# Will this change to a Trainium2 kernel pass its check?

The kernel runs 3 model parts in a row (gte, moonl, ernie) on the 8 cores of one Trainium2 chip. It is written with Tile and Bass and kept as a source tree under src/, which a build step joins into one file. The check builds it, runs it in the instruction-level simulator with the race detector on, and compares the outputs with a reference. The source before the change passes.

## The change

~~~diff
--- a/src/common/arena.py
+++ b/src/common/arena.py
@@ -4,7 +4,7 @@
 CONST, CONST_END = 16 * KB, 21 * KB
 LAND, LAND_END = 21 * KB, 58 * KB
 ACTS, ACTS_END = 58 * KB, 97 * KB
-W0, W1, W2, W3, END = 97 * KB, 142 * KB, 154 * KB, 186 * KB, 223 * KB + 512
+W0, W1, W2, W3, END = 97 * KB, 125 * KB, 137 * KB, 171 * KB, 223 * KB + 512
 BANK = 512
 def place(nc, plan):
     return SimpleNamespace(**{n: nc.alloc_sbuf_tensor_at(n, list(shape), dtype, offset=off) for n, (off, shape, dtype) in plan.items()})
--- a/src/common/exchange.py
+++ b/src/common/exchange.py
@@ -14,6 +14,12 @@
         peer = get_hbm_peer(arm.pa)
         k.nc.gpsimd.remote_dma(dst, src, remote_sem=arrived, local_sem=sent, pid=peer.peer_pid, routing_id=peer.peer_routing_id,
                                dma_engine_mask=peer.peer_dma_mask)
+def to_die(k, dst, src, x, arrived, sent):
+    for arm in k.nc.gpsimd.switch_core_id(n=ARMS):
+        peer = PhysicalAddress.from_phys(logical_to_physical_core_id(arm.logical ^ x))
+        mask = get_dma_mask_from_physical(arm.pa.phys, peer.phys)
+        assert mask == 0xFFFF, (arm.logical, x, mask)
+        k.nc.gpsimd.remote_dma(dst, src, remote_sem=arrived, local_sem=sent, pid=peer.pnc, routing_id=peer.rid, dma_engine_mask=mask)
 def route_to_first(arm):
     first = PhysicalAddress.from_phys(logical_to_physical_core_id(arm.logical - arm.logical % 8))
     return first, get_dma_mask_from_physical(arm.pa.phys, first.phys)
--- a/src/common/mlp.py
+++ b/src/common/mlp.py
@@ -1,39 +1,58 @@
 from src.common.isa import ALU
+SLOTS = 4
+def bank(k, cfg, b, g, j):
+    n = SLOTS * cfg.TOK
+    return k.bank.f32(b, n, rows=(0, cfg.TILES[cfg.GROUPS[g][0]][1]), at=j * n)
+def whole(k, cfg, b, g):
+    return k.bank.f32(b, len(cfg.GROUPS[g]) * SLOTS * cfg.TOK, rows=(0, cfg.TILES[cfg.GROUPS[g][0]][1]))
 def up_pe(k, cfg, xp, wg, wu, g, g0):
     pe, s = k.nc.tensor, k.s
-    tiles = cfg.GROUPS[g]
     if g >= 2:
         pe.wait_ge(s.hd, g0 + g - 1)
-    for w, bank, sem in ((wg, g % 2, s.gt), (wu, 2 + g % 2, s.up)):
-        ps = k.bank.f32(bank, len(tiles) * 2 * cfg.TOK).rearrange("p (j s n) -> p j s n", j=len(tiles), s=2)
-        for j, m in enumerate(tiles):
+    for w, b, sem in ((wg, g % 2, s.gt), (wu, 2 + g % 2, s.up)):
+        for j, f in enumerate(cfg.GROUPS[g]):
+            first, n = cfg.TILES[f]
+            out = bank(k, cfg, b, g, j).rearrange("p (s n) -> p s n", s=SLOTS)
             for t in range(cfg.KT):
-                last = pe.matmul(ps[:, j], w[:, t, m * 128 : (m + 1) * 128], xp[:, :, t, :], start=t == 0, stop=t == cfg.KT - 1)
+                last = pe.matmul(out, w[:, t, first : first + n], xp[:, :, t, :], start=t == 0, stop=t == cfg.KT - 1)
         last.then_inc(sem, 1)
 def up_act(k, cfg, buf, g, g0):
     act, s = k.nc.scalar, k.s
-    n = len(cfg.GROUPS[g]) * 2 * cfg.TOK
+    src = whole(k, cfg, g % 2, g)
     act.wait_ge(s.gt, g0 + g + 1)
     if g >= 2:
         act.wait_ge(s.hd, g0 + g - 1)
-    act.activation(buf[:, g % 2, :n], k.bank.f32(g % 2, n), cfg.FUNC).then_inc(s.ga, 1)
+    act.activation(buf[: src.shape[0], g % 2, : src.shape[1]], src, cfg.FUNC).then_inc(s.ga, 1)
 def up_dve(k, cfg, buf, hid, g, g0):
     dve, s = k.nc.vector, k.s
-    tiles = cfg.GROUPS[g]
-    n = len(tiles) * 2 * cfg.TOK
+    src, tiles = whole(k, cfg, 2 + g % 2, g), cfg.GROUPS[g]
     dve.wait_ge(s.up, g0 + g + 1)
     dve.wait_ge(s.ga, g0 + g + 1)
-    out = hid[:, tiles[0] : tiles[-1] + 1, :].rearrange("p m n -> p (m n)")
-    dve.tensor_tensor(out, buf[:, g % 2, :n], k.bank.f32(2 + g % 2, n), op=ALU.mult).then_inc(s.hd, 1)
-def down_pe(k, cfg, hid, wd, slot, bank, g0):
+    out = hid[: src.shape[0], tiles[0] : tiles[-1] + 1, :].rearrange("p m n -> p (m n)")
+    dve.tensor_tensor(out, buf[: src.shape[0], g % 2, : src.shape[1]], src, op=ALU.mult).then_inc(s.hd, 1)
+def down_pe(k, cfg, hid, wd, slot, g0):
     pe, s = k.nc.tensor, k.s
-    ps = k.bank.f32(bank, cfg.KT * cfg.TOK)
+    ps = k.bank.f32(4 + slot, cfg.KT * cfg.TOK)
     for g, tiles in enumerate(cfg.GROUPS):
-        if slot:
+        if slot == 1:
             pe.wait_ge(s.hd, g0 + g + 1)
         for f in tiles:
+            n = cfg.TILES[f][1]
             for m in range(cfg.KT):
-                last = pe.matmul(ps[:, m * cfg.TOK : (m + 1) * cfg.TOK], wd[:, f, m * 128 : (m + 1) * 128],
-                                 hid[:, f, slot * cfg.TOK : (slot + 1) * cfg.TOK], start=f == 0 and m == 0, stop=f == cfg.FT - 1 and m == cfg.KT - 1)
+                last = pe.matmul(ps[:, m * cfg.TOK : (m + 1) * cfg.TOK], wd[:n, f, m * 128 : (m + 1) * 128], hid[:n, f, slot * cfg.TOK : (slot + 1) * cfg.TOK],
+                                 start=f == 0 and m == 0, stop=f == len(cfg.TILES) - 1 and m == cfg.KT - 1)
     last.then_inc(s.dn, 1)
+def parts_act(k, cfg, part, d0, p0):
+    act, s = k.nc.scalar, k.s
+    for x in range(1, SLOTS):
+        act.wait_ge(s.dn, d0 + x)
+        act.copy(part[:, x - 1], k.bank.f32(4 + x, cfg.KT * cfg.TOK)).then_inc(s.pt, 1)
+def sum_dve(k, x, recv, u, arrived, u0):
+    dve, s = k.nc.vector, k.s
+    dve.wait_ge(arrived, 16 * (SLOTS - 1))
+    for j in range(SLOTS - 1):
+        if j:
+            dve.wait_ge(s.su, u0 + j)
+        dve.tensor_tensor(u, u if j else x, recv[:, j], op=ALU.add).then_inc(s.su, 1)
+    dve.wait_ge(s.su, u0 + SLOTS - 1)
 
--- a/src/common/shards.py
+++ b/src/common/shards.py
@@ -1,5 +1,6 @@
 PAIR = ("core_a", "core_b")
 HALF = "hbm"
+DIE = ("core_b", "hbm")
 CORE = ("core_a", "core_b", "hbm")
 def spec():
     out = {}
@@ -7,9 +8,9 @@
         out[f"gte_w_{n}"] = (None, PAIR)
         out[f"gte_b_{n}"] = (PAIR,)
     for layer in ("gte", "moonl"):
-        out[f"{layer}_w_gate"] = (None, HALF)
-        out[f"{layer}_w_up"] = (None, HALF)
-        out[f"{layer}_w_down"] = (HALF, None)
+        out[f"{layer}_w_gate"] = (None, DIE)
+        out[f"{layer}_w_up"] = (None, DIE)
+        out[f"{layer}_w_down"] = (DIE, None)
     for n in ("q", "k", "v"):
         out[f"ernie_w_{n}"] = (None, HALF)
     out["ernie_w_o"] = (HALF, None)
--- a/src/ernie/keys.py
+++ b/src/ernie/keys.py
@@ -7,6 +7,8 @@
     pe, e, s = k.nc.tensor, k.e, k.s
     if g == 0:
         landed(k, pe, "kc")
+    if g == 4:
+        pe.wait_ge(s.pt, 6)
     if g >= 2:
         pe.wait_ge(s.kev_a if g % 2 else s.kev_d, g // 2)
     for x, n in enumerate(GROUPS[g]):
--- a/src/ernie/loads.py
+++ b/src/ernie/loads.py
@@ -9,14 +9,15 @@
     return cache(k, "kc", k.e.kc, "ernie_k_past")
 def values(k):
     return cache(k, "vc", k.e.vc, "ernie_v_past")
-def proj(k):
+def small(k):
     e = k.e
-    small = pieces("ewk", e.ewk[:], by_row(k, "ernie_w_k"), 8) + pieces("ewv", e.ewv[:], by_row(k, "ernie_w_v"), 8)
-    return small + pieces("ewq", e.ewq[:], by_row(k, "ernie_w_q"), 2)
+    return pieces("ewk", e.ewk[:], by_row(k, "ernie_w_k"), 8) + pieces("ewv", e.ewv[:], by_row(k, "ernie_w_v"), 8) + pieces("ewd", e.ewd[:], by_row(k, "ernie_w_down"), 3)
+def queries(k):
+    return pieces("ewq", k.e.ewq[:], by_row(k, "ernie_w_q"), 2)
 def out_w(k):
     return pieces("ewo", k.e.ewo[:], by_row(k, "ernie_w_o"), 2)
-def mlp_w(k):
-    e = k.e
-    up = pieces("ewg", e.ewg[:], by_row(k, "ernie_w_gate"), 4) + pieces("ewu", e.ewu[:], by_row(k, "ernie_w_up"), 4)
-    return up + pieces("ewd", e.ewd[:], by_row(k, "ernie_w_down"), 3)
+def gate_w(k):
+    return pieces("ewg", k.e.ewg[:], by_row(k, "ernie_w_gate"), 4)
+def up_w(k):
+    return pieces("ewu", k.e.ewu[:], by_row(k, "ernie_w_up"), 4)
 
--- a/src/ernie/plan.py
+++ b/src/ernie/plan.py
@@ -1,12 +1,13 @@
-from src.common.arena import ACTS_END, END, KB, W0, W1, W3, stack
+from src.common.arena import END, KB, W0, W1, W2, W3, stack
 from src.common.isa import BF, F32, P
 from src.moonl import plan as moonl
 LATER = moonl.KEEP["latA"][0]
 KEEP = {**stack(LATER, LATER + 2 * KB, ("h2R", (24, 1024), BF)), **stack(LATER + 2 * KB, LATER + 5 * KB, ("parts", (P, 8, 192), BF)), **stack(LATER + 5 * KB, LATER + 6 * KB, ("x2A", (P, 8, 24), F32))}
-CACHE = stack(W3, END, ("kc", (P, 6, 11, 128), BF), ("vc", (P, 6, 11, 128), BF))
-TURNED = stack(moonl.ACT_END, ACTS_END, ("kT", (P, 66, 128), BF))
-PROJ = {**stack(W1, W1 + 16 * KB, ("ewq", (P, 8, 1024), BF)), **stack(W1 + 38 * KB, W3, ("ewk", (P, 8, 128), BF), ("ewv", (P, 8, 128), BF))}
-MLP = stack(W0, W1, ("ewo", (P, 8, 1024), BF), ("ewg", (P, 8, 384), BF), ("ewu", (P, 8, 384), BF), ("ewd", (P, 3, 1024), BF))
+CACHE = stack(W3, W3 + 34 * KB, ("kc", (P, 6, 11, 128), BF), ("vc", (P, 6, 11, 128), BF))
+TURNED = stack(W0, W1, ("kT", (P, 66, 128), BF), ("ewg", (P, 8, 384), BF))
+PROJ = stack(W3 + 34 * KB, END, ("ewq", (P, 8, 1024), BF))
+SMALL = stack(W2 + 22 * KB + 512, W3, ("ewk", (P, 8, 128), BF), ("ewv", (P, 8, 128), BF), ("ewd", (P, 3, 1024), BF))
+MLP = stack(W2, W3, ("ewo", (P, 8, 1024), BF), ("ewu", (P, 8, 384), BF))
 PARTNER = stack(moonl.BASE, moonl.ACT["x2"][0], ("x6", (P, 2, 8, 3), BF), ("xoR", (P, 8, 3), F32))
 ACTS = stack(
     moonl.ACT["x2"][0], moonl.ACT["mact"][0],
@@ -16,5 +17,5 @@
     ("eact", (P, 72), F32), ("ehid", (P, 3, 24), BF), ("epart", (P, 192), BF), ("yT", (P, 8, 24), BF),
 )
 ROWS = {**stack(moonl.ACT["mhid"][0], moonl.ACT["mpart"][0], ("erows", (24, 1024), BF)), **stack(moonl.ACT["mact"][0] + 2 * KB, moonl.ACT["mhid"][0], ("hrow", (3, 1024), BF))}
-PLAN = {**KEEP, **CACHE, **TURNED, **PROJ, **MLP, **PARTNER, **ACTS, **ROWS}
+PLAN = {**KEEP, **CACHE, **TURNED, **PROJ, **SMALL, **MLP, **PARTNER, **ACTS, **ROWS}
 
--- a/src/gte/config.py
+++ b/src/gte/config.py
@@ -4,11 +4,12 @@
 KT = D // 128
 TOK = 80
 HALF_TOK = 40
-FT = 12
-GROUPS = [(0, 1, 2), (3, 4, 5), (6, 7, 8), (9, 10, 11)]
+FF = 768
+HIDDEN = [(128 * f, 128) for f in range(6)]
+GROUPS = [(f,) for f in range(6)]
 FUNC = ACT.Gelu_apprx_tanh
 EPS = 1e-5
 SCALE = 0.125
 TILES = ((0, 1, 2), (3, 4), (5, 6, 7))
-CFG = SimpleNamespace(KT=KT, TOK=TOK, FT=FT, GROUPS=GROUPS, FUNC=FUNC)
+CFG = SimpleNamespace(KT=KT, TOK=TOK, TILES=HIDDEN, GROUPS=GROUPS, FUNC=FUNC)
 
--- a/src/gte/loads.py
+++ b/src/gte/loads.py
@@ -17,9 +17,9 @@
     out += [load("gwo", g.woB[64 * x : 64 * x + 64], wo[128:192, x::2]) for x in range(2)]
     return out
 def gate_w(k):
-    return pieces("gwg", k.g.wg[:], by_row(k, "gte_w_gate"), 1)
+    return pieces("gwg", k.g.wg[:], by_row(k, "gte_w_gate"), 3)
 def up_w(k):
-    return pieces("gwu", k.g.wu[:], by_row(k, "gte_w_up"), 1)
+    return pieces("gwu", k.g.wu[:], by_row(k, "gte_w_up"), 3)
 def down_w(k):
     return pieces("gwd", k.g.wd[:], by_row(k, "gte_w_down"), 2)
 
--- a/src/gte/mlp.py
+++ b/src/gte/mlp.py
@@ -1,7 +1,6 @@
 from src.common import exchange, mlp, norms, warm
 from src.common.consts import col
 from src.common.exchange import GOT
-from src.common.isa import ALU
 from src.common.stream import landed
 from src.gte.config import CFG
 from src.gte.oproj import sums
@@ -12,39 +11,37 @@
     pe.wait_ge(s.no, 1)
     pe.wait_ge(s.nz, 2)
     pe.wait_ge(s.nr, 1)
-    pe.wait_ge(s.xx1, GOT)
+    pe.wait_ge(s.xx1, 3 * GOT)
     landed(k, pe, "gwg")
     landed(k, pe, "gwu")
-    for j in range(4):
+    for j in range(6):
         mlp.up_pe(k, CFG, g.x1T[:], g.wg, g.wu, j, 0)
     landed(k, pe, "gwd")
-    mlp.down_pe(k, CFG, g.hid, g.wd, 1, 4, 0)
-    mlp.down_pe(k, CFG, g.hid, g.wd, 0, 5, 0)
-    norms.ln_pe(k, 1, 0, g.zb[:], g.sq[:], sums(k, 6), 7)
-    warm.keep(k, 6, 7)
+    for slot in (1, 2, 3, 0):
+        mlp.down_pe(k, CFG, g.hid, g.wd, slot, 0)
+    norms.ln_pe(k, 1, 0, g.zb[:], g.sq[:], sums(k, 0), 1)
+    warm.keep(k, 6, 1)
 def act(k):
     act, g, s = k.nc.scalar, k.g, k.s
     act.preload_act_table(CFG.FUNC)
-    for j in range(4):
+    for j in range(6):
         mlp.up_act(k, CFG, g.act, j, 0)
     act.preload_act_table_set(norms.TABLES)
-    act.wait_ge(s.dn, 1)
-    act.copy(g.part[:], k.bank.f32(4, 480)).then_inc(s.pt, 1)
-    norms.ln_act(k, 1, 0, g.c[:], g.sq[:], g.rs[:], sums(k, 6), k.c.eps[:, 0:1])
+    mlp.parts_act(k, CFG, g.part, 0, 0)
+    norms.ln_act(k, 1, 0, g.c[:], g.sq[:], g.rs[:], sums(k, 0), k.c.eps[:, 0:1])
 def dve(k):
     dve, g, s = k.nc.vector, k.g, k.s
-    for j in range(4):
+    for j in range(6):
         mlp.up_dve(k, CFG, g.act, g.hid, j, 0)
     dve.wait_ge(s.no, 2)
-    dve.wait_ge(s.xp1, GOT)
-    dve.tensor_tensor(g.u[:], g.x1[:].rearrange("p t n -> p (t n)"), g.psum[:], op=ALU.add).then_inc(s.su, 1)
-    dve.wait_ge(s.su, 1)
-    dve.wait_ge(s.dn, 2)
-    norms.ln_dve_sum(k, 1, tiles(k.bank.f32(5, 480)), tiles(g.u[:]), g.zb[:], g.z[:])
-    norms.ln_dve(k, 1, 0, g.z[:], g.c[:], g.xg[:], g.rs[:], sums(k, 6), col(k, "gte_b_m"), (g.y0T[:],))
+    mlp.sum_dve(k, g.x1[:].rearrange("p t n -> p (t n)"), g.psum, g.u[:], s.xp1, 0)
+    dve.wait_ge(s.dn, 4)
+    norms.ln_dve_sum(k, 1, tiles(k.bank.f32(4, 480)), tiles(g.u[:]), g.zb[:], g.z[:])
+    norms.ln_dve(k, 1, 0, g.z[:], g.c[:], g.xg[:], g.rs[:], sums(k, 0), col(k, "gte_b_m"), (g.y0T[:],))
 def pool(k):
     g, s = k.g, k.s
-    k.nc.gpsimd.wait_ge(s.pt, 1)
-    exchange.to_partner(k, g.psum[:], g.part[:], s.xp1, s.s_part)
+    for x in range(1, 4):
+        k.nc.gpsimd.wait_ge(s.pt, x)
+        exchange.to_die(k, g.psum[:, x - 1], g.part[:, x - 1], x, s.xp1, s.s_part)
     norms.ln_pool(k, 1, 0, g.c[:], g.xg[:], col(k, "gte_g_m"))
 
--- a/src/gte/oproj.py
+++ b/src/gte/oproj.py
@@ -51,5 +51,6 @@
     g, s = k.g, k.s
     norms.ln_pool(k, 0, 0, g.c[:], g.xg[:], col(k, "gte_g_a"))
     k.nc.gpsimd.wait_ge(s.no, 1)
-    exchange.to_partner(k, g.x1T[:, 1], g.x1T[:, 0], s.xx1, s.s_x1)
+    for x in range(1, 4):
+        exchange.to_die(k, g.x1T[:, x], g.x1T[:, 0], x, s.xx1, s.s_x1)
 
--- a/src/gte/plan.py
+++ b/src/gte/plan.py
@@ -1,9 +1,8 @@
 from src.common.arena import ACTS, ACTS_END, KB, LAND, W0, W1, W2, W3, stack
 from src.common.isa import BF, F32, P
 KEEP = stack(LAND, LAND + 16 * KB, ("land0", (80, 8, 768), BF), ("recv", (40, 8, 192), BF))
-MLP = stack(W0, W1, ("wg", (P, 6, 1536), BF), ("wu", (P, 6, 1536), BF))
+MLP = stack(W0, W1, ("wg", (P, 6, 768), BF), ("wu", (P, 6, 768), BF), ("wd", (P, 6, 768), BF))
 WO = stack(W1, W2, ("woA", (P, 4, 768), BF), ("woB", (P, 2, 768), BF))
-WD = stack(W3 - 18 * KB, W3, ("wd", (P, 12, 768), BF))
 IN = stack(
     W2, W3,
     ("x", (P, 5, 768), BF), ("cs", (P, 2, 5, 32), BF), ("cs4", (P, 5, 2, 128), BF), ("wq", (P, 6, 192), BF), ("wk", (P, 6, 192), BF), ("wv", (P, 6, 192), BF),
@@ -18,8 +17,8 @@
 ACT = stack(
     ACTS + 1920, ACTS_END - 3 * KB,
     ("y0T", (P, 6, 80), BF), ("rows", (80, 768), BF), ("zb", (P, 6, 80), BF), ("z", (P, 6, 80), F32), ("c", (P, 6, 80), F32), ("xg", (P, 6, 80), F32), ("sq", (P, 6, 80), BF),
-    ("rs", (P, 80), F32), ("x1", (P, 6, 80), F32), ("x1T", (P, 2, 6, 80), BF), ("act", (P, 2, 480), F32), ("hid", (P, 12, 160), BF), ("part", (P, 480), BF),
-    ("psum", (P, 480), BF), ("u", (P, 480), F32), ("mT", (P, 6, 80), BF),
+    ("rs", (P, 80), F32), ("x1", (P, 6, 80), F32), ("x1T", (P, 4, 6, 80), BF), ("act", (P, 2, 320), F32), ("hid", (P, 6, 320), BF), ("part", (P, 3, 480), BF),
+    ("psum", (P, 3, 480), BF), ("u", (P, 480), F32), ("mT", (P, 6, 80), BF),
 )
-PLAN = {**KEEP, **MLP, **WO, **WD, **IN, **ATT, **OWN, **ACT}
+PLAN = {**KEEP, **MLP, **WO, **IN, **ATT, **OWN, **ACT}
 
--- a/src/moonl/config.py
+++ b/src/moonl/config.py
@@ -1,10 +1,12 @@
 from types import SimpleNamespace
 from src.common.isa import ACT
-KT, TOK, FT = 8, 64, 11
-GROUPS = [(0, 1, 2, 3), (4, 5, 6, 7), (8, 9, 10)]
+KT, TOK = 8, 64
+FF = 704
+HIDDEN = [(128 * f, 128) for f in range(5)] + [(640, 64)]
+GROUPS = [(0, 1), (2, 3), (4,), (5,)]
 FUNC = ACT.Silu
 EPS = 1e-6
 SCALE = 0.132680694
 BLOCKS = 4
-CFG = SimpleNamespace(KT=KT, TOK=TOK, FT=FT, GROUPS=GROUPS, FUNC=FUNC)
+CFG = SimpleNamespace(KT=KT, TOK=TOK, TILES=HIDDEN, GROUPS=GROUPS, FUNC=FUNC)
 
--- a/src/moonl/loads.py
+++ b/src/moonl/loads.py
@@ -13,11 +13,9 @@
 def out_w(k):
     wo = k.ins["moonl_w_o"][:, :].rearrange("(h r x) d -> h x r d", h=2, r=8)
     return [x for pair in zip(*(pieces("mwo", k.m.mwo[64 * h : 64 * h + 64], wo[h], 4) for h in range(2))) for x in pair]
-def gate_w(k):
-    return pieces("mwg", k.m.mwg[:], by_row(k, "moonl_w_gate"), 1)
-def up_w(k):
-    return pieces("mwu", k.m.mwu[:], by_row(k, "moonl_w_up"), 1)
+def gate_up_w(k):
+    return pieces("mwg", k.m.mwg[:], by_row(k, "moonl_w_gate"), 2) + pieces("mwu", k.m.mwu[:], by_row(k, "moonl_w_up"), 2)
 def down_w(k):
-    m, src = k.m, by_row(k, "moonl_w_down")
-    return pieces("mwd", m.mwd[:, 0:4], src[:, 0:4], 2) + pieces("mwd", m.mwd[:, 4:11], src[:, 4:11], 2)
+    m, src = k.m, k.ins["moonl_w_down"]
+    return pieces("mwd", m.mwd[:, 0:5], src[0:640, :].rearrange("(t p) n -> p t n", p=128), 2) + [load("mwd", m.mwd[0:64, 5], src[640:704, :])]
 
--- a/src/moonl/mlp.py
+++ b/src/moonl/mlp.py
@@ -6,46 +6,44 @@
 def pe(k, between):
     pe, m, s = k.nc.tensor, k.m, k.s
     pe.wait_ge(s.no, 5)
-    pe.wait_ge(s.xx2, GOT)
+    pe.wait_ge(s.xx2, 3 * GOT)
     landed(k, pe, "mwg")
     landed(k, pe, "mwu")
-    for g in range(3):
-        mlp.up_pe(k, CFG, m.h2[:], m.mwg, m.mwu, g, 4)
+    for g in range(4):
+        mlp.up_pe(k, CFG, m.h2[:], m.mwg, m.mwu, g, 6)
     between(0)
     landed(k, pe, "mwd")
-    mlp.down_pe(k, CFG, m.mhid, m.mwd, 1, 4, 4)
+    for slot in (1, 2, 3, 0):
+        if slot == 2:
+            pe.wait_ge(s.kev_a, 2)
+            pe.wait_ge(s.kev_d, 2)
+        mlp.down_pe(k, CFG, m.mhid, m.mwd, slot, 6)
     between(1)
-    mlp.down_pe(k, CFG, m.mhid, m.mwd, 0, 5, 4)
-    between(2)
 def act(k, between):
     act, m, s = k.nc.scalar, k.m, k.s
     act.preload_act_table(CFG.FUNC)
-    for g in range(3):
-        mlp.up_act(k, CFG, m.mact, g, 4)
+    for g in range(4):
+        mlp.up_act(k, CFG, m.mact, g, 6)
     between(0)
     act.preload_act_table_set(norms.TABLES)
-    act.wait_ge(s.dn, 3)
-    act.copy(m.mpart[:], k.bank.f32(4, 512)).then_inc(s.pt, 1)
+    mlp.parts_act(k, CFG, m.mpart, 4, 3)
     between(1)
-    between(2)
 def dve(k, between):
     dve, m, s = k.nc.vector, k.m, k.s
     x6 = k.e.x6
-    for g in range(3):
-        mlp.up_dve(k, CFG, m.mact, m.mhid, g, 4)
+    for g in range(4):
+        mlp.up_dve(k, CFG, m.mact, m.mhid, g, 6)
     between(0)
+    mlp.sum_dve(k, m.x2[:].rearrange("p t n -> p (t n)"), m.mrecv, m.mu[:], s.xp2, 3)
+    dve.wait_ge(s.dn, 8)
+    first = lambda ap: ap.rearrange("p (t n) -> p t n", t=8)[:, :, 0:3]
+    dve.tensor_tensor(x6[:, 0], first(k.bank.f32(4, 512)), first(m.mu[:]), op=ALU.add).then_inc(s.y3, 1)
     between(1)
-    dve.wait_ge(s.xp2, GOT)
-    dve.tensor_tensor(m.mu[:], m.x2[:].rearrange("p t n -> p (t n)"), m.mrecv[:], op=ALU.add).then_inc(s.su, 1)
-    dve.wait_ge(s.su, 2)
-    dve.wait_ge(s.dn, 4)
-    first = lambda ap: ap.rearrange("p (t n) -> p t n", t=8)[:, :, 0:3]
-    dve.tensor_tensor(x6[:, 0], first(k.bank.f32(5, 512)), first(m.mu[:]), op=ALU.add).then_inc(s.y3, 1)
-    between(2)
-    dve.tensor_tensor(m.y1T[:].rearrange("p t n -> p (t n)"), k.bank.f32(5, 512), m.mu[:], op=ALU.add).then_inc(s.y1, 1)
+    dve.tensor_tensor(m.y1T[:].rearrange("p t n -> p (t n)"), k.bank.f32(4, 512), m.mu[:], op=ALU.add).then_inc(s.y1, 1)
 def pool(k):
-    k.nc.gpsimd.wait_ge(k.s.pt, 2)
-    exchange.to_partner(k, k.m.mrecv[:], k.m.mpart[:], k.s.xp2, k.s.s_mpart)
+    for x in range(1, 4):
+        k.nc.gpsimd.wait_ge(k.s.pt, 3 + x)
+        exchange.to_die(k, k.m.mrecv[:, x - 1], k.m.mpart[:, x - 1], x, k.s.xp2, k.s.s_mpart)
     k.nc.gpsimd.wait_ge(k.s.y3, 1)
     exchange.to_partner(k, k.e.x6[:, 1], k.e.x6[:, 0], k.s.xy, k.s.s_y)
 
--- a/src/moonl/oproj.py
+++ b/src/moonl/oproj.py
@@ -42,5 +42,6 @@
     rms_dve(k, 2, 1, m.xg2[:], m.rs2[:], m.h2[:, 0])
 def pool(k):
     k.nc.gpsimd.wait_ge(k.s.no, 5)
-    exchange.to_partner(k, k.m.h2[:, 1], k.m.h2[:, 0], k.s.xx2, k.s.s_h2)
+    for x in range(1, 4):
+        exchange.to_die(k, k.m.h2[:, x], k.m.h2[:, 0], x, k.s.xx2, k.s.s_h2)
 
--- a/src/moonl/plan.py
+++ b/src/moonl/plan.py
@@ -1,9 +1,9 @@
-from src.common.arena import ACTS, ACTS_END, END, KB, LAND, LAND_END, W0, W1, W2, W3, stack
+from src.common.arena import ACTS, ACTS_END, END, KB, LAND, LAND_END, W1, W2, W3, stack
 from src.common.isa import BF, F32, P
 KEEP = stack(LAND + 16 * KB, LAND_END, ("land1", (64, 8, 1024), BF), ("latA", (P, 8, 2, 64), BF), ("krA", (96, 8, 64), BF), ("qA", (96, 8, 128), BF))
-MLP = stack(W0, W1, ("mwg", (P, 8, 1408), BF), ("mwu", (P, 8, 1408), BF))
-OUT = stack(W1, W3, ("mwo", (P, 8, 1024), BF), ("mwd", (P, 11, 1024), BF))
-IN = stack(W3, END, ("wq9", (P, 9, 12, 128), BF), ("wkv", (P, 8, 288), BF), ("lift", (P, 2, 2, 128), BF), ("tab", (64, 2, 16), BF), ("tab8", (64, 2, 8, 16), BF))
+MLP = {**stack(W1, W2, ("mwd", (P, 6, 1024), BF)), **stack(W2, W3, ("mwg", (P, 8, 704), BF), ("mwu", (P, 8, 704), BF))}
+OUT = stack(W3 + 34 * KB, END, ("mwo", (P, 8, 1024), BF))
+IN = stack(W3, W3 + 34 * KB, ("wq9", (P, 9, 12, 128), BF), ("wkv", (P, 8, 288), BF), ("lift", (P, 2, 2, 128), BF), ("tab", (64, 2, 16), BF), ("tab8", (64, 2, 8, 16), BF))
 BASE = ACTS + 1920 + 960 + 1536
 ATT = stack(
     BASE, ACTS_END,
@@ -14,11 +14,11 @@
 )
 ACT = stack(
     BASE, ACTS_END,
-    ("mixR", (64, 8, 128), BF), ("x2", (P, 8, 64), F32), ("xg2", (P, 8, 64), F32), ("rs2", (P, 64), F32), ("h2", (P, 2, 8, 64), BF),
-    ("mact", (P, 2, 512), F32), ("mhid", (P, 11, 128), BF), ("mpart", (P, 512), BF), ("mrecv", (P, 512), BF), ("y1T", (P, 8, 64), BF),
+    ("mixR", (64, 8, 128), BF), ("x2", (P, 8, 64), F32), ("xg2", (P, 8, 64), F32), ("rs2", (P, 64), F32), ("h2", (P, 4, 8, 64), BF),
+    ("mact", (P, 2, 512), F32), ("mhid", (P, 6, 256), BF), ("mpart", (P, 3, 512), BF), ("mrecv", (P, 3, 512), BF), ("y1T", (P, 8, 64), BF),
 )
 LATE = {**stack(ACT["xg2"][0], ACT["rs2"][0], ("mu", (P, 512), F32)), **stack(ACT["mact"][0], ACT["mhid"][0], ("mrows", (64, 1024), BF)),
-        **stack(ACT["mpart"][0], ACT["y1T"][0], ("sq2", (P, 8, 64), BF), ("mixT", (P, 8, 64), BF))}
+        **stack(ACT["mpart"][0], ACT["mrecv"][0], ("sq2", (P, 8, 64), BF)), **stack(ACT["mrecv"][0], ACT["y1T"][0], ("mixT", (P, 8, 64), BF))}
 ACT_END = ACT["y1T"][0] + 1024
 PLAN = {**KEEP, **MLP, **OUT, **IN, **ATT, **ACT, **LATE}
 
--- a/src/moonl/proj.py
+++ b/src/moonl/proj.py
@@ -64,7 +64,7 @@
     rotate(dve, s.rq, 0, (m.qr[:, 0], m.qr[:, 1]), halves[:, :, 0], halves[:, :, 1], cos, sin, [m.mt[:, j] for j in range(4)])
 def pool(k):
     pool, m, s = k.nc.gpsimd, k.m, k.s
-    for sem, sends in ((s.s_mix, 2), (s.s_x1, 1), (s.s_part, 1)):
+    for sem, sends in ((s.s_mix, 2), (s.s_x1, 3), (s.s_part, 3)):
         pool.wait_ge(sem, sends * SENT)
     pool.wait_ge(s.lx, 1)
     exchange.to_all(k, m.krA[64:96], m.krT[64:96, :], s.xk, s.s_lat, "repeat", "R p f -> S p R f")
--- a/src/schedule.py
+++ b/src/schedule.py
@@ -29,16 +29,15 @@
 from src.moonl import rows as m_rows
 def loads(k):
     s, gate = k.s, stream.gate
-    gwu, gwd, mwu, mwd, kc = g_loads.up_w(k), g_loads.down_w(k), m_loads.up_w(k), m_loads.down_w(k), e_loads.keys(k)
-    items = g_loads.own(k) + m_loads.queries(k) + gwu[:4]
-    items += [gate(s.s_mix, 2 * SENT)] + gwu[4:] + gwd[:4]
-    items += [gate(s.s_x1, SENT)] + gwd[4:] + m_loads.latent(k) + m_loads.out_w(k) + mwd[:2]
-    items += [gate(s.s_part, SENT), gate(s.up, 4)] + m_loads.gate_w(k) + mwu[:2]
-    items += [gate(s.s_lat, 4 * SENT)] + mwu[2:] + mwd[2:] + [gate(s.vp, 4)] + kc[:2]
-    items += [gate(s.s_mmix, SENT)] + kc[2:]
-    items += [gate(s.s_h2, SENT)] + e_loads.values(k) + e_loads.proj(k)
-    items += [gate(s.s_mpart, SENT)] + e_loads.out_w(k)
-    items += [gate(s.s_y, SENT)] + e_loads.mlp_w(k)
+    mwo, values = m_loads.out_w(k), e_loads.values(k)
+    items = g_loads.own(k) + g_loads.up_w(k) + g_loads.down_w(k) + m_loads.queries(k)
+    items += [gate(s.s_mix, 2 * SENT)] + m_loads.latent(k) + mwo[:2]
+    items += [gate(s.s_x1, 3 * SENT)] + mwo[2:] + m_loads.gate_up_w(k)
+    items += [gate(s.s_part, 3 * SENT)] + m_loads.down_w(k) + e_loads.small(k) + [gate(s.dn, 4)] + e_loads.gate_w(k)
+    items += [gate(s.s_lat, 4 * SENT), gate(s.vp, 4)] + e_loads.keys(k) + values[:2]
+    items += [gate(s.s_mmix, SENT)] + values[2:]
+    items += [gate(s.s_h2, 3 * SENT)] + e_loads.queries(k)
+    items += [gate(s.up, 10)] + e_loads.out_w(k) + e_loads.up_w(k)
     return items
 def sp(k):
     nc, s = k.nc, k.s
@@ -77,7 +76,8 @@
     m_rows.pool(k)
     e_oproj.pool(k)
     e_mlp.pool(k)
-    nc.gpsimd.wait_ge(s.sent, 7 * SENT)
+    for sem, sends in ((s.s_mpart, 3), (s.s_y, 1), (s.sent, 7)):
+        nc.gpsimd.wait_ge(sem, sends * SENT)
 def pe(k):
     k.pid_pe = k.nc.tensor.partition_id()
     k.nc.tensor.wait_ge(k.s.ones, 1)
@@ -95,7 +95,7 @@
     m_lift.pe(k)
     m_attn.pe(k, k.ma)
     m_oproj.pe(k)
-    m_mlp.pe(k, lambda g: [e_keys.pe(k, n) for n in range(3 * g, 3 * g + 3)])
+    m_mlp.pe(k, lambda x: [e_keys.pe(k, n) for n in (range(4), range(4, 9))[x]])
     e_qkv.pe(k)
     e_attn.pe(k)
     m_rows.pe(k)
@@ -116,7 +116,7 @@
     m_lift.act(k)
     attention.act(k, k.ma)
     m_oproj.act(k)
-    m_mlp.act(k, lambda g: [e_keys.take(k, n) for n in range(3 * g, 3 * g + 3) if n % 2])
+    m_mlp.act(k, lambda x: [e_keys.take(k, n) for n in ((1, 3), (5, 7))[x]])
     e_qkv.act(k)
     e_attn.act(k)
     e_oproj.act(k)
@@ -136,7 +136,7 @@
     m_lift.dve(k)
     attention.dve(k, k.ma)
     m_oproj.dve(k)
-    m_mlp.dve(k, lambda g: [e_keys.take(k, n) for n in range(3 * g, 3 * g + 3) if n % 2 == 0])
+    m_mlp.dve(k, lambda x: [e_keys.take(k, n) for n in ((0, 2), (4, 6, 8))[x]])
     e_qkv.dve(k)
     e_attn.dve(k)
     m_rows.dve(k)
~~~

## Review

The diff reorders the loads in src/schedule.py around stream.gate, changes piece counts and moves tiles between W0 and END. Which lines define gate, pieces, load, landed and by_row?

~~~text
$ grep -rnE 'gate\(|pieces\(|def |landed\(|by_row' src/common
src/common/params.py:2:def pe(k):
src/common/params.py:11:def dve(k):
src/common/isa.py:5:def cast(ap, inner):
src/common/isa.py:7:def spread(ap, at, count):
src/common/warm.py:2:def keep(k, n, bank):
src/common/arena.py:9:def place(nc, plan):
src/common/arena.py:11:def stack(start, end, *items):
src/common/arena.py:22:    def __init__(self, nc):
src/common/arena.py:24:    def f32(self, bank, cols, rows=(0, P), at=0):
src/common/arena.py:26:    def bf(self, bank, cols, rows=(0, P), at=0):
src/common/stream.py:3:def load(name, dst, src):
src/common/stream.py:5:def gate(sem, count):
src/common/stream.py:7:def places(items):
src/common/stream.py:12:def issue(k, items, i=0, window=WINDOW):
src/common/stream.py:23:def landed(k, engine, name):
src/common/stream.py:26:def pieces(name, dst, src, tiles):
src/common/stream.py:29:def by_row(k, name):
src/common/mlp.py:2:def up_pe(k, cfg, xp, wg, wu, g, g0):
src/common/mlp.py:13:def up_act(k, cfg, buf, g, g0):
src/common/mlp.py:20:def up_dve(k, cfg, buf, hid, g, g0):
src/common/mlp.py:28:def down_pe(k, cfg, hid, wd, slot, bank, g0):
src/common/consts.py:14:def tables(nc):
src/common/consts.py:24:def col(k, name):
src/common/consts.py:27:def act_loads(k):
src/common/consts.py:36:def pool_loads(k):
src/common/consts.py:44:def pool(k):
src/common/rope.py:2:def rotate(engine, sem, n, out, lo, hi, cos, sin, t):
src/common/attention.py:2:def pe(k, a):
src/common/attention.py:4:    def score(n):
src/common/attention.py:8:    def mix(n):
src/common/attention.py:33:def pool(k, a):
src/common/attention.py:41:def act(k, a):
src/common/attention.py:51:def dve(k, a):
src/common/attention.py:53:    def maxima(n):
src/common/attention.py:58:    def normal(h):
src/common/exchange.py:7:def to_all(k, dst, src, arrived, sent, kind, pattern, **sizes):
src/common/exchange.py:9:def hello(k):
src/common/exchange.py:12:def to_partner(k, dst, src, arrived, sent):
src/common/exchange.py:17:def route_to_first(arm):
src/common/exchange.py:20:def to_first(k, slots, src, arrived):
(52 lines in all)
~~~

The grep showed gate, places, issue, landed, pieces and by_row all in src/common/stream.py, at lines 3 to 29. How does issue order the loads: is a gate blocking in queue order, and is a semaphore lane reused?

~~~text
$ cat -n src/common/stream.py | sed -n '1,35p'
1	from src.common.sems import RING
2	WINDOW = 4
3	def load(name, dst, src):
4	    return (name, dst, src)
5	def gate(sem, count):
6	    return (None, sem, count)
7	def places(items):
8	    at = {}
9	    for i, (name, _, _) in enumerate(x for x in items if x[0]):
10	        at.setdefault(name, []).append(i)
11	    return at
12	def issue(k, items, i=0, window=WINDOW):
13	    sp, ring = k.nc.sync, k.s.ring
14	    for name, a, b in items:
15	        if name is None:
16	            sp.wait_ge(a, b)
17	            continue
18	        for j in (i - RING, i - window):
19	            if j >= 0 and (j == i - window or window < RING):
20	                sp.wait_ge(ring[j % RING], 16 * (j // RING + 1))
21	        sp.dma_start(a, b).then_inc(ring[i % RING], 16)
22	        i += 1
23	def landed(k, engine, name):
24	    for i in k.at[name][-RING:]:
25	        engine.wait_ge(k.s.ring[i % RING], 16 * (i // RING + 1))
26	def pieces(name, dst, src, tiles):
27	    n = dst.shape[1]
28	    return [load(name, dst[:, t : min(t + tiles, n)], src[:, t : min(t + tiles, n)]) for t in range(0, n, tiles)]
29	def by_row(k, name):
30	    return k.ins[name][:, :].rearrange("(t p) n -> p t n", p=128)
~~~

The lines showed that issue holds the sync queue at each gate, throttles by the load window places earlier (four by default), and waits on ring lanes; landed waits for the last RING loads of a name. RING is imported from src/common/sems.py and the order is set in src/schedule.py. What gates and engine orders do lines 28 to 107 of the schedule hold?

~~~text
$ cat -n src/schedule.py | sed -n '28,107p'
28	from src.moonl import reorder as m_reorder
29	from src.moonl import rows as m_rows
30	def loads(k):
31	    s, gate = k.s, stream.gate
32	    gwu, gwd, mwu, mwd, kc = g_loads.up_w(k), g_loads.down_w(k), m_loads.up_w(k), m_loads.down_w(k), e_loads.keys(k)
33	    items = g_loads.own(k) + m_loads.queries(k) + gwu[:4]
34	    items += [gate(s.s_mix, 2 * SENT)] + gwu[4:] + gwd[:4]
35	    items += [gate(s.s_x1, SENT)] + gwd[4:] + m_loads.latent(k) + m_loads.out_w(k) + mwd[:2]
36	    items += [gate(s.s_part, SENT), gate(s.up, 4)] + m_loads.gate_w(k) + mwu[:2]
37	    items += [gate(s.s_lat, 4 * SENT)] + mwu[2:] + mwd[2:] + [gate(s.vp, 4)] + kc[:2]
38	    items += [gate(s.s_mmix, SENT)] + kc[2:]
39	    items += [gate(s.s_h2, SENT)] + e_loads.values(k) + e_loads.proj(k)
40	    items += [gate(s.s_mpart, SENT)] + e_loads.out_w(k)
41	    items += [gate(s.s_y, SENT)] + e_loads.mlp_w(k)
42	    return items
43	def sp(k):
44	    nc, s = k.nc, k.s
45	    first = g_loads.inputs(k) + g_loads.out_w(k) + g_loads.gate_w(k)
46	    stream.issue(k, first, window=sems.RING)
47	    k.pid = nc.sync.partition_id()
48	    rest = loads(k)
49	    k.at = stream.places(first + rest)
50	    stream.issue(k, rest, len(first))
51	    for arrived, n, done in ((s.l0, 2, s.done0), (s.l1, 4, s.done1)):
52	        nc.sync.wait_ge(s.rw, n)
53	        nc.sync.wait_ge(arrived, FIRST_GOT)
54	        nc.sync.nop().then_inc(done, 1)
55	def pool(k):
56	    nc, s = k.nc, k.s
57	    consts.pool(k)
58	    g_qkv.pool_zeros(k)
59	    g_turn.pool(k)
60	    g_qkv.pool(k)
61	    exchange.hello(k)
62	    consts.pool_loads(k)
63	    attention.pool(k, k.ga)
64	    g_attn.pool(k)
65	    g_oproj.pool(k)
66	    m_reorder.pool(k)
67	    g_mlp.pool(k)
68	    m_inp.pool(k)
69	    m_proj.pool(k)
70	    m_lift.pool(k)
71	    g_rows.pool(k)
72	    attention.pool(k, k.ma)
73	    e_mlp.clear(k)
74	    m_attn.pool(k)
75	    m_oproj.pool(k)
76	    m_mlp.pool(k)
77	    m_rows.pool(k)
78	    e_oproj.pool(k)
79	    e_mlp.pool(k)
80	    nc.gpsimd.wait_ge(s.sent, 7 * SENT)
81	def pe(k):
82	    k.pid_pe = k.nc.tensor.partition_id()
83	    k.nc.tensor.wait_ge(k.s.ones, 1)
84	    warm.keep(k, 4, 7)
85	    g_turn.pe(k)
86	    g_qkv.pe(k)
87	    g_attn.pe(k, k.ga)
88	    g_turn.pe_own(k)
89	    params.pe(k)
90	    g_oproj.pe(k)
91	    g_mlp.pe(k)
92	    m_inp.pe(k)
93	    m_proj.pe(k)
94	    g_rows.pe(k)
95	    m_lift.pe(k)
96	    m_attn.pe(k, k.ma)
97	    m_oproj.pe(k)
98	    m_mlp.pe(k, lambda g: [e_keys.pe(k, n) for n in range(3 * g, 3 * g + 3)])
99	    e_qkv.pe(k)
100	    e_attn.pe(k)
101	    m_rows.pe(k)
102	    e_oproj.pe(k)
103	    e_mlp.pe(k)
104	    e_mlp.finish_pe(k)
105	def act(k):
106	    consts.act_loads(k)
107	    k.nc.scalar.preload_act_table_set("natural_log_exp_and_others")
~~~

Lines 12 to 25 of src/common/stream.py gave the throttle; the diff changes many waits on counted semaphores. Which lines of src/ wait on or increment the semaphores, so that each gate of the new load order can be tied to its producer?

~~~text
$ grep -rnE 'RING|s\.(gt|up|ga|hd|dn|pt|su|vp|s_[a-z0-9]+|xx1|xx2|xp1|xp2|kev_a|kev_d|sent)\b' src
src/gte/mlp.py:15:    pe.wait_ge(s.xx1, GOT)
src/gte/mlp.py:31:    act.wait_ge(s.dn, 1)
src/gte/mlp.py:32:    act.copy(g.part[:], k.bank.f32(4, 480)).then_inc(s.pt, 1)
src/gte/mlp.py:39:    dve.wait_ge(s.xp1, GOT)
src/gte/mlp.py:40:    dve.tensor_tensor(g.u[:], g.x1[:].rearrange("p t n -> p (t n)"), g.psum[:], op=ALU.add).then_inc(s.su, 1)
src/gte/mlp.py:41:    dve.wait_ge(s.su, 1)
src/gte/mlp.py:42:    dve.wait_ge(s.dn, 2)
src/gte/mlp.py:47:    k.nc.gpsimd.wait_ge(s.pt, 1)
src/gte/mlp.py:48:    exchange.to_partner(k, g.psum[:], g.part[:], s.xp1, s.s_part)
src/gte/attn.py:47:        exchange.to_all(k, k.g.recv[24 * part : 24 + 16 * part], k.g.mix[64 * part : 64 * part + 64, 0:x], k.s.xa, k.s.s_mix, "rearrange",
src/gte/qkv.py:41:        last.then_inc(s.vp, 1)
src/gte/qkv.py:52:        act.wait_ge(s.vp, i + 1)
src/gte/oproj.py:54:    exchange.to_partner(k, g.x1T[:, 1], g.x1T[:, 0], s.xx1, s.s_x1)
src/ernie/attn.py:11:    pe.wait_ge(s.kev_d, 5)
src/ernie/attn.py:12:    pe.wait_ge(s.kev_a, 4)
src/ernie/oproj.py:57:    exchange.to_partner(k, e.xoR[:], e.xoS[:], s.xo, s.sent)
src/ernie/oproj.py:59:    exchange.to_all(k, e.h2R[:], e.hrow[:], s.xh, s.sent, "repeat", "R i n -> S (R i) n")
src/ernie/keys.py:11:        pe.wait_ge(s.kev_a if g % 2 else s.kev_d, g // 2)
src/ernie/keys.py:17:    engine, copy, sem = (k.nc.scalar, k.nc.scalar.copy, s.kev_a) if g % 2 else (k.nc.vector, k.nc.vector.tensor_copy, s.kev_d)
src/ernie/keys.py:19:        engine.wait_ge(s.s_mmix, SENT)
src/moonl/proj.py:67:    for sem, sends in ((s.s_mix, 2), (s.s_x1, 1), (s.s_part, 1)):
src/moonl/proj.py:70:    exchange.to_all(k, m.krA[64:96], m.krT[64:96, :], s.xk, s.s_lat, "repeat", "R p f -> S p R f")
src/moonl/proj.py:72:    exchange.to_all(k, m.latA[:].rearrange("p r t n -> p r (t n)"), m.latT[:].rearrange("p t n -> p (t n)"), s.xl, s.s_lat, "repeat", "R p f -> S p R f")
src/moonl/proj.py:74:    exchange.to_all(k, m.qA[0:64], m.qn[:], s.xn, s.s_lat, "rearrange", "R (h d) S n -> S d R (h n)", h=2)
src/moonl/proj.py:76:    exchange.to_all(k, m.qA[64:96], m.qr[:].rearrange("p x h n -> p x (h n)"), s.xr, s.s_lat, "rearrange", "R (S d) x c -> S (x d) R c", d=16)
src/moonl/mlp.py:9:    pe.wait_ge(s.xx2, GOT)
src/moonl/mlp.py:27:    act.wait_ge(s.dn, 3)
src/moonl/mlp.py:28:    act.copy(m.mpart[:], k.bank.f32(4, 512)).then_inc(s.pt, 1)
src/moonl/mlp.py:38:    dve.wait_ge(s.xp2, GOT)
src/moonl/mlp.py:39:    dve.tensor_tensor(m.mu[:], m.x2[:].rearrange("p t n -> p (t n)"), m.mrecv[:], op=ALU.add).then_inc(s.su, 1)
src/moonl/mlp.py:40:    dve.wait_ge(s.su, 2)
src/moonl/mlp.py:41:    dve.wait_ge(s.dn, 4)
src/moonl/mlp.py:47:    k.nc.gpsimd.wait_ge(k.s.pt, 2)
src/moonl/mlp.py:48:    exchange.to_partner(k, k.m.mrecv[:], k.m.mpart[:], k.s.xp2, k.s.s_mpart)
src/moonl/mlp.py:50:    exchange.to_partner(k, k.e.x6[:, 1], k.e.x6[:, 0], k.s.xy, k.s.s_y)
src/moonl/attn.py:46:    k.nc.gpsimd.wait_ge(k.s.s_lat, 4 * SENT)
src/moonl/attn.py:48:    exchange.to_all(k, m.mixR[:], m.mix[:], k.s.xm, k.s.s_mmix, "rearrange", "R (S i) b n -> S (b i) R n", i=16)
src/moonl/lift.py:22:    last.then_inc(s.vp, 1)
src/moonl/lift.py:39:    dve.wait_ge(s.vp, 4)
src/moonl/oproj.py:45:    exchange.to_partner(k, k.m.h2[:, 1], k.m.h2[:, 0], k.s.xx2, k.s.s_h2)
(72 lines in all)
~~~

The schedule lines showed every old gate in sync order, and the capped grep tied most gates to producers but did not show src/ernie/mlp.py or RING. The new down_pe uses banks 4 to 7: which code in src/ names a PSUM bank or calls k.bank?

~~~text
$ grep -rnE 'bank\.(f32|bf)|BANK|sums\(|RING =|\.keep\(' src
src/gte/turn.py:15:    return k.bank.bf(6 + j, 640)
src/gte/turn.py:26:        warm.keep(k, WARM[n], 5)
src/gte/turn.py:29:        last = pe.transpose(k.bank.bf(4, 2, at=2 * part), k.c.b_rows[:, 128 * part : 128 * part + 128], k.c.id[:2, :2])
src/gte/turn.py:41:        last = pe.transpose(k.bank.bf(1, 480)[:, 80 * t : 80 * t + 80], g.xo[:, t * 128 : t * 128 + 128], k.c.id[:80, :80])
src/gte/turn.py:63:    nc.vector.tensor_copy(c.qkb[:], k.bank.bf(4, 4)).then_inc(s.par, 1)
src/gte/turn.py:73:    k.nc.scalar.copy(k.g.xoT[:].rearrange("p t n -> p (t n)"), k.bank.bf(1, 480)).then_inc(k.s.own, 1)
src/gte/mlp.py:23:    norms.ln_pe(k, 1, 0, g.zb[:], g.sq[:], sums(k, 6), 7)
src/gte/mlp.py:24:    warm.keep(k, 6, 7)
src/gte/mlp.py:32:    act.copy(g.part[:], k.bank.f32(4, 480)).then_inc(s.pt, 1)
src/gte/mlp.py:33:    norms.ln_act(k, 1, 0, g.c[:], g.sq[:], g.rs[:], sums(k, 6), k.c.eps[:, 0:1])
src/gte/mlp.py:43:    norms.ln_dve_sum(k, 1, tiles(k.bank.f32(5, 480)), tiles(g.u[:]), g.zb[:], g.z[:])
src/gte/mlp.py:44:    norms.ln_dve(k, 1, 0, g.z[:], g.c[:], g.xg[:], g.rs[:], sums(k, 6), col(k, "gte_b_m"), (g.y0T[:],))
src/gte/attn.py:16:        return k.bank.f32(2 * (n % 2), 640, rows=(0, 64 if n == 7 else 128))
src/gte/attn.py:18:        return k.bank.f32(4 + (5 * h + i) % 2, 320)
src/gte/attn.py:29:        return k.bank.f32(6 + h % 2, 195).rearrange("p (x d) -> p x d", d=65)
src/gte/rows.py:6:        last = pe.transpose(k.bank.bf(7, 768, rows=(0, 80))[:, t * 128 : t * 128 + 128], g.y0T[:, t, :], k.c.id[:])
src/gte/rows.py:11:    dve.tensor_copy(g.rows[:], k.bank.bf(7, 768, rows=(0, 80))).then_inc(s.rw, 1)
src/gte/qkv.py:4:BANKS = ((4, 5), (6, 7), (0, 1))
src/gte/qkv.py:5:VBANKS = ((2, (0, 1)), (3, (2, 3)), (4, (4,)))
src/gte/qkv.py:7:    return k.bank.f32(BANKS[b][part], 320)
src/gte/qkv.py:9:    bank, tiles = VBANKS[i]
src/gte/qkv.py:10:    return k.bank.f32(bank, 192 * len(tiles)).rearrange("p (t n) -> p t n", n=192)
src/gte/qkv.py:34:    for i, (_, tiles) in enumerate(VBANKS):
src/gte/qkv.py:51:    for i, (_, tiles) in enumerate(VBANKS):
src/gte/oproj.py:6:    return k.bank.f32(0, 480).rearrange("p (t n) -> p t n", t=6)
src/gte/oproj.py:7:def sums(k, bank):
src/gte/oproj.py:8:    return k.bank.f32(bank, 80), k.bank.f32(bank, 80, at=80)
src/gte/oproj.py:13:    warm.keep(k, 6, 5)
src/gte/oproj.py:22:    warm.keep(k, 2, 5)
src/gte/oproj.py:29:    norms.ln_pe(k, 0, 0, g.zb[:], g.sq[:], sums(k, 1), 5)
src/gte/oproj.py:30:    warm.keep(k, 7, 5)
src/gte/oproj.py:32:    return k.bank.bf(2, 480).rearrange("p (t n) -> p t n", t=6)
src/gte/oproj.py:43:    norms.ln_act(k, 0, 0, g.c[:], g.sq[:], g.rs[:], sums(k, 1), k.c.eps[:, 0:1])
src/gte/oproj.py:49:    norms.ln_dve(k, 0, 0, g.z[:], g.c[:], g.xg[:], g.rs[:], sums(k, 1), col(k, "gte_b_a"), (g.x1T[:, 0], g.x1[:]))
src/ernie/mlp.py:12:        out = k.bank.f32(bank, 72).rearrange("p (f n) -> p f n", f=FT)
src/ernie/mlp.py:18:    y = k.bank.f32(6, 192).rearrange("p (t n) -> p t n", t=8)
src/ernie/mlp.py:27:    act.activation(e.eact[:], k.bank.f32(4, 72), ACT.Silu).then_inc(s.eh, 1)
src/ernie/mlp.py:29:    act.copy(e.epart[:], k.bank.f32(6, 192)).then_inc(s.ed, 1)
src/ernie/mlp.py:34:    dve.tensor_tensor(e.ehid[:].rearrange("p f n -> p (f n)"), e.eact[:], k.bank.f32(5, 72), op=ALU.mult).then_inc(s.eh, 1)
src/ernie/mlp.py:53:        last = pe.matmul(k.bank.f32(7, 192), k.c.id[:], e.parts[:, r, :], start=r == 0, stop=r == 7)
(124 lines in all)
~~~

The schedule diff moves the key groups between the MLP matmuls. Which banks do the groups of src/ernie/keys.py write, who empties them, and on which counts?

~~~text
$ cat -n src/ernie/keys.py | sed -n '1,30p'
1	from src.common.exchange import SENT
2	from src.common.stream import landed
3	GROUPS = [list(range(g, min(g + 8, 66))) for g in range(0, 66, 8)]
4	def bank(k, g):
5	    return k.bank.bf(6 + g % 2, 128 * len(GROUPS[g]))
6	def pe(k, g):
7	    pe, e, s = k.nc.tensor, k.e, k.s
8	    if g == 0:
9	        landed(k, pe, "kc")
10	    if g >= 2:
11	        pe.wait_ge(s.kev_a if g % 2 else s.kev_d, g // 2)
12	    for x, n in enumerate(GROUPS[g]):
13	        last = pe.transpose(bank(k, g)[:, 128 * x : 128 * x + 128], e.kc[:, n // 11, n % 11, :], k.c.id[:])
14	    last.then_inc(s.kp, 1)
15	def take(k, g):
16	    s = k.s
17	    engine, copy, sem = (k.nc.scalar, k.nc.scalar.copy, s.kev_a) if g % 2 else (k.nc.vector, k.nc.vector.tensor_copy, s.kev_d)
18	    if g < 2:
19	        engine.wait_ge(s.s_mmix, SENT)
20	    engine.wait_ge(s.kp, g + 1)
21	    first = GROUPS[g][0]
22	    copy(k.e.kT[:, first : first + len(GROUPS[g])].rearrange("p t n -> p (t n)"), bank(k, g)).then_inc(sem, 1)
~~~

The hunk of src/common/arena.py moves W1, W2 and W3, and the plan hunks place their tiles in the new regions. Which tiles of the first layer lie in W2 to END and in the activation area, at what sizes?

~~~text
$ cat -n src/gte/plan.py | sed -n '1,30p'
1	from src.common.arena import ACTS, ACTS_END, KB, LAND, W0, W1, W2, W3, stack
2	from src.common.isa import BF, F32, P
3	KEEP = stack(LAND, LAND + 16 * KB, ("land0", (80, 8, 768), BF), ("recv", (40, 8, 192), BF))
4	MLP = stack(W0, W1, ("wg", (P, 6, 1536), BF), ("wu", (P, 6, 1536), BF))
5	WO = stack(W1, W2, ("woA", (P, 4, 768), BF), ("woB", (P, 2, 768), BF))
6	WD = stack(W3 - 18 * KB, W3, ("wd", (P, 12, 768), BF))
7	IN = stack(
8	    W2, W3,
9	    ("x", (P, 5, 768), BF), ("cs", (P, 2, 5, 32), BF), ("cs4", (P, 5, 2, 128), BF), ("wq", (P, 6, 192), BF), ("wk", (P, 6, 192), BF), ("wv", (P, 6, 192), BF),
10	    ("wqh", (P, 6, 2, 128), BF), ("wkh", (P, 6, 2, 128), BF), ("bv", (1, 192), BF), ("xT", (P, 6, 640), BF),
11	)
12	ATT = stack(
13	    ACTS, ACTS_END,
14	    ("mix", (P, 3, 192), BF), ("cosT", (P, 640), BF), ("sinT", (P, 640), BF), ("raw", (P, 3, 2, 320), BF), ("q", (P, 2, 320), BF), ("qm", (P, 640), BF), ("kk", (P, 2, 640), BF), ("t", (P, 2, 2, 320), BF),
15	    ("v", (P, 5, 3, 65), BF), ("pT", (P, 2, 5, 384), BF), ("diag", (P, 8, 128), BF), ("mx", (P, 8), F32), ("rc", (P, 2, 3), F32),
16	)
17	OWN = stack(ACTS_END - 3 * KB, ACTS_END, ("xo", (80, 768), BF), ("xoT", (P, 6, 80), BF))
18	ACT = stack(
19	    ACTS + 1920, ACTS_END - 3 * KB,
20	    ("y0T", (P, 6, 80), BF), ("rows", (80, 768), BF), ("zb", (P, 6, 80), BF), ("z", (P, 6, 80), F32), ("c", (P, 6, 80), F32), ("xg", (P, 6, 80), F32), ("sq", (P, 6, 80), BF),
21	    ("rs", (P, 80), F32), ("x1", (P, 6, 80), F32), ("x1T", (P, 2, 6, 80), BF), ("act", (P, 2, 480), F32), ("hid", (P, 12, 160), BF), ("part", (P, 480), BF),
22	    ("psum", (P, 480), BF), ("u", (P, 480), F32), ("mT", (P, 6, 80), BF),
23	)
24	PLAN = {**KEEP, **MLP, **WO, **WD, **IN, **ATT, **OWN, **ACT}
~~~

Groups use banks 6 and 7, and group 4 waits for s.pt 6; the first-layer inputs sum to 32000 bytes and fit W2 to W3. The diff moves the late reads to bank 4 and the second norm's sums to bank 0 of src/gte/mlp.py. Which banks do the moonl stages after them write?

~~~text
$ grep -rnE 'bank\.(f32|bf)|BANKS|sums\(|\.keep\(|bank\(|ln_pe|rms_pe|y1, |nz|s\.no,' src/moonl
src/moonl/proj.py:10:    pe.wait_ge(s.no, 4)
src/moonl/proj.py:12:        ps = k.bank.f32(bank, cols.stop - cols.start, rows=(0, 64))
src/moonl/proj.py:17:    pr = k.bank.f32(3, 256).rearrange("p (j n) -> p j n", j=4)
src/moonl/proj.py:18:    pn = k.bank.f32(2, 512).rearrange("p (j n) -> p j n", j=8)
src/moonl/proj.py:30:    pe.transpose(k.bank.bf(5, 64, rows=(64, 96)), m.kr[:], k.c.id[:64, :64]).then_inc(s.ltt, 1)
src/moonl/proj.py:33:        last = pe.transpose(k.bank.bf(6, 128)[:, 64 * t : 64 * t + 64], m.lat[:, t * 128 : t * 128 + 128], k.c.id[:64, :64])
src/moonl/proj.py:41:    act.activation(m.junk[:], k.bank.f32(1, 256, rows=(0, 64)), ACT.Square, accum_out=m.ss[:]).then_inc(s.la, 1)
src/moonl/proj.py:47:    act.copy(m.krT[64:96, :], k.bank.bf(5, 64, rows=(64, 96))).then_inc(s.lx, 1)
src/moonl/proj.py:49:    act.copy(m.qn[:].rearrange("p j n -> p (j n)"), k.bank.f32(2, 512)).then_inc(s.qx, 1)
src/moonl/proj.py:53:    pk = k.bank.f32(4, 32, rows=(0, 64))
src/moonl/proj.py:56:    dve.tensor_scalar(m.lat[:], k.bank.f32(1, 256, rows=(0, 64)), m.ss[:], None, op0=ALU.mult).then_inc(s.la, 1)
src/moonl/proj.py:58:    pl = k.bank.bf(6, 128).rearrange("p (t n) -> p t n", t=2)
src/moonl/proj.py:62:    halves = k.bank.f32(3, 256).rearrange("p (h x n) -> p h x n", h=2, x=2)
src/moonl/mlp.py:8:    pe.wait_ge(s.no, 5)
src/moonl/mlp.py:28:    act.copy(m.mpart[:], k.bank.f32(4, 512)).then_inc(s.pt, 1)
src/moonl/mlp.py:43:    dve.tensor_tensor(x6[:, 0], first(k.bank.f32(5, 512)), first(m.mu[:]), op=ALU.add).then_inc(s.y3, 1)
src/moonl/mlp.py:45:    dve.tensor_tensor(m.y1T[:].rearrange("p t n -> p (t n)"), k.bank.f32(5, 512), m.mu[:], op=ALU.add).then_inc(s.y1, 1)
src/moonl/attn.py:8:        return k.bank.f32(n % 4, 128 * (n % 4 + 1))
src/moonl/attn.py:10:        return k.bank.f32(4 + b % 2, 512 - 128 * b)
src/moonl/attn.py:23:        return k.bank.f32(6 + h, 260).rearrange("p (b d) -> p b d", d=65)
src/moonl/rows.py:4:    pe.wait_ge(s.y1, 1)
src/moonl/rows.py:6:        last = pe.transpose(k.bank.bf(7, 1024, rows=(0, 64))[:, t * 128 : t * 128 + 128], m.y1T[:, t, :], k.c.id[:])
src/moonl/rows.py:11:    dve.tensor_copy(m.mrows[:], k.bank.bf(7, 1024, rows=(0, 64))).then_inc(s.rw, 1)
src/moonl/lift.py:10:    warm.keep(k, 6, 1)
src/moonl/lift.py:15:            last = pe.matmul(k.bank.f32(h, 512, rows=(0, 64)), m.lift[:, t, h, 0:64], m.latP[:, t, :], start=t == 0, stop=t == 1)
src/moonl/lift.py:20:            last = pe.matmul(k.bank.f32(2, 512)[:, 128 * b : 128 * b + 128].rearrange("p (h e) -> p h e", h=2), m.latP[:, t, b * 128 : b * 128 + 128],
src/moonl/lift.py:27:        act.copy(m.mk[0:64, h, :], k.bank.f32(h, 512, rows=(0, 64))).then_inc(s.ke, 1)
src/moonl/lift.py:40:    dve.tensor_copy(m.mv[:, :, :, 0:64], k.bank.f32(2, 512).rearrange("p (b h e) -> p b h e", b=4, h=2)).then_inc(s.vv, 1)
src/moonl/inp.py:4:from src.common.norms import rms_act, rms_dve, rms_pe
src/moonl/inp.py:11:    k.nc.scalar.wait_ge(k.s.no, 3)
src/moonl/inp.py:12:    rms_act(k, 2, 0, x(k, 0, 5), m.msq[:], m.mrs[:], k.bank.f32(0, 64), 8, k.c.eps[:, 1:2])
src/moonl/inp.py:16:    pt = k.bank.bf(5, 128)
src/moonl/inp.py:20:    rms_pe(k, 2, 0, m.msq[:], k.bank.f32(0, 64), TILES)
src/moonl/inp.py:21:    warm.keep(k, 5, 7)
src/moonl/inp.py:25:    dve.wait_ge(s.no, 3)
src/moonl/inp.py:29:    dve.tensor_copy(m.csT[:].rearrange("p j n -> p (j n)"), k.bank.bf(5, 128)).then_inc(s.mtc, 1)
src/moonl/oproj.py:5:from src.common.norms import rms_act, rms_dve, rms_pe
src/moonl/oproj.py:9:    return k.bank.f32(0, 512).rearrange("p (t n) -> p t n", t=8)
src/moonl/oproj.py:15:    warm.keep(k, 6, 5)
src/moonl/oproj.py:18:        last = pe.transpose(k.bank.bf(6, 512)[:, 64 * r : 64 * r + 64], m.mixR[:, r, :], k.c.id[:64, :64])
(47 lines in all)
~~~

The y1T read of bank 4 comes after the last key groups on the vector engine. The result before did not show the banks of the stages that follow in src/ernie. Which do they write, behind which waits?

~~~text
$ grep -rnE 'bank\.(f32|bf)|pe\.wait|landed\(k, pe|def pe|\.keep\(|bank\(|s\.y1|s\.y3|s\.xy|_bank|range\(4' src/ernie
src/ernie/mlp.py:6:def pe(k):
src/ernie/mlp.py:9:        landed(k, pe, name)
src/ernie/mlp.py:10:    pe.wait_ge(s.er3, 2)
src/ernie/mlp.py:12:        out = k.bank.f32(bank, 72).rearrange("p (f n) -> p f n", f=FT)
src/ernie/mlp.py:17:    pe.wait_ge(s.eh, 2)
src/ernie/mlp.py:18:    y = k.bank.f32(6, 192).rearrange("p (t n) -> p t n", t=8)
src/ernie/mlp.py:27:    act.activation(e.eact[:], k.bank.f32(4, 72), ACT.Silu).then_inc(s.eh, 1)
src/ernie/mlp.py:29:    act.copy(e.epart[:], k.bank.f32(6, 192)).then_inc(s.ed, 1)
src/ernie/mlp.py:34:    dve.tensor_tensor(e.ehid[:].rearrange("p f n -> p (f n)"), e.eact[:], k.bank.f32(5, 72), op=ALU.mult).then_inc(s.eh, 1)
src/ernie/mlp.py:50:    pe.wait_ge(s.ef, 2)
src/ernie/mlp.py:51:    pe.wait_ge(s.xf, FIRST_GOT)
src/ernie/mlp.py:53:        last = pe.matmul(k.bank.f32(7, 192), k.c.id[:], e.parts[:, r, :], start=r == 0, stop=r == 7)
src/ernie/mlp.py:55:    pe.wait_ge(s.ey, 2)
src/ernie/mlp.py:57:        for t in range(4):
src/ernie/mlp.py:58:            last = pe.transpose(k.bank.bf(half, 512, rows=(0, 24))[:, t * 128 : t * 128 + 128], e.yT[:, 4 * half + t, :], k.c.id[:])
src/ernie/mlp.py:65:    dve.tensor_tensor(out, k.bank.f32(7, 192).rearrange("p (t r i) -> p t r i", t=8, r=8), e.x2A[:].rearrange("p r (t i) -> p t r i", t=8), op=ALU.add).then_inc(s.ey, 1)
src/ernie/mlp.py:67:    dve.tensor_copy(e.erows[:, 0:512], k.bank.bf(0, 512, rows=(0, 24))).then_inc(s.done2, 1)
src/ernie/mlp.py:71:    act.copy(e.erows[:, 512:1024], k.bank.bf(1, 512, rows=(0, 24))).then_inc(s.done2, 1)
src/ernie/attn.py:5:def bank(k, part):
src/ernie/attn.py:7:    return k.bank.f32(b, COLS * n).rearrange("p (t c) -> p t c", c=COLS)
src/ernie/attn.py:8:def pe(k):
src/ernie/attn.py:10:    pe.wait_ge(s.er, 3)
src/ernie/attn.py:11:    pe.wait_ge(s.kev_d, 5)
src/ernie/attn.py:12:    pe.wait_ge(s.kev_a, 4)
src/ernie/attn.py:13:    new = k.bank.f32(5, COLS)
src/ernie/attn.py:20:                last = pe.matmul(bank(k, part)[:, t, 8 * j : 8 * j + 8], e.kT[:, 11 * j + first + t, :], e.eq6[:, 0:8, j], start=t == 0 and j == 0, stop=t == n - 1 and j == SEQ - 1)
src/ernie/attn.py:22:    pe.wait_ge(s.em, 4)
src/ernie/attn.py:23:    pe.transpose(k.bank.f32(6, 128, rows=(0, COLS)), e.m1[:], k.c.id_f[:]).then_inc(s.emp, 1)
src/ernie/attn.py:24:    pe.wait_ge(s.em, 6)
src/ernie/attn.py:26:        pe.matmul(bank(k, part), k.c.ones[:COLS, :], spread(e.dg[:], 1, n), start=False, stop=True, skip_group_check=True).then_inc(s.emp, 1)
src/ernie/attn.py:28:    landed(k, pe, "vc")
src/ernie/attn.py:29:    pe.wait_ge(s.ew, 2)
src/ernie/attn.py:31:        last = pe.matmul(k.bank.f32(0, COLS), k.c.ones[:], e.pT[:, t, :], start=t == 0, stop=t == NK - 1)
src/ernie/attn.py:35:            last = pe.matmul(k.bank.f32(1, COLS)[:, 8 * j : 8 * j + 8], e.vc[:, j, t, :], e.pT[:, t, 8 * j : 8 * j + 8], start=t == 0, stop=t == NK - 1)
src/ernie/attn.py:41:        act.activation(e.pT[:, first : first + n, :], bank(k, part), ACT.Exp, scale=SCALE).then_inc(s.ew, 1)
src/ernie/attn.py:43:    act.activation(e.pn[:], k.bank.f32(5, COLS), ACT.Exp, scale=SCALE).then_inc(s.ew, 1)
src/ernie/attn.py:48:        dve.tensor_reduce(dst[:], bank(k, part).rearrange("p t c -> p c t"), axis=AX.X, op=ALU.max).then_inc(s.em, 1)
src/ernie/attn.py:50:    dve.tensor_tensor(e.m1[:], e.m1[:], k.bank.f32(5, COLS), op=ALU.max).then_inc(s.em, 1)
src/ernie/attn.py:54:    dve.tensor_reduce(e.m3[:], k.bank.f32(6, 128, rows=(0, COLS)), axis=AX.X, op=ALU.max).then_inc(s.em, 1)
src/ernie/attn.py:61:    dve.tensor_tensor(e.tot[:], k.bank.f32(0, COLS), e.pn[:], op=ALU.add).then_inc(s.en, 1)
(76 lines in all)
~~~

The moonl plan hunk enlarges ACT by the new slots, so ACT tiles may now reach the attention tiles that remote sends still read. At which offsets do the tiles of ATT lie?

~~~text
$ cat -n src/moonl/plan.py | sed -n '1,28p'
1	from src.common.arena import ACTS, ACTS_END, END, KB, LAND, LAND_END, W0, W1, W2, W3, stack
2	from src.common.isa import BF, F32, P
3	KEEP = stack(LAND + 16 * KB, LAND_END, ("land1", (64, 8, 1024), BF), ("latA", (P, 8, 2, 64), BF), ("krA", (96, 8, 64), BF), ("qA", (96, 8, 128), BF))
4	MLP = stack(W0, W1, ("mwg", (P, 8, 1408), BF), ("mwu", (P, 8, 1408), BF))
5	OUT = stack(W1, W3, ("mwo", (P, 8, 1024), BF), ("mwd", (P, 11, 1024), BF))
6	IN = stack(W3, END, ("wq9", (P, 9, 12, 128), BF), ("wkv", (P, 8, 288), BF), ("lift", (P, 2, 2, 128), BF), ("tab", (64, 2, 16), BF), ("tab8", (64, 2, 8, 16), BF))
7	BASE = ACTS + 1920 + 960 + 1536
8	ATT = stack(
9	    BASE, ACTS_END,
10	    ("msq", (P, 6, 64), BF), ("mxg", (P, 8, 64), F32), ("mrs", (P, 64), F32), ("h", (P, 8, 64), BF), ("csT", (P, 2, 64), BF), ("qn", (P, 8, 64), BF), ("qr", (P, 2, 2, 64), BF),
11	    ("mt", (P, 4, 2, 64), F32), ("kt", (64, 4, 16), F32), ("ss", (64, 1), F32), ("junk", (64, 256), BF), ("lat", (64, 256), BF), ("kr", (64, 32), BF), ("latT", (P, 2, 64), BF),
12	    ("krT", (96, 64), BF), ("latP", (P, 2, 512), BF), ("mq", (96, 2, 512), BF), ("mk", (96, 2, 512), BF), ("mv", (P, 4, 2, 65), BF), ("mpT", (P, 2, 4, 512), BF),
13	    ("mdiag", (P, 8, 128), BF), ("mmx", (P, 8), F32), ("mrc", (P, 2, 4), F32), ("mix", (P, 4, 128), BF),
14	)
15	ACT = stack(
16	    BASE, ACTS_END,
17	    ("mixR", (64, 8, 128), BF), ("x2", (P, 8, 64), F32), ("xg2", (P, 8, 64), F32), ("rs2", (P, 64), F32), ("h2", (P, 2, 8, 64), BF),
18	    ("mact", (P, 2, 512), F32), ("mhid", (P, 11, 128), BF), ("mpart", (P, 512), BF), ("mrecv", (P, 512), BF), ("y1T", (P, 8, 64), BF),
19	)
20	LATE = {**stack(ACT["xg2"][0], ACT["rs2"][0], ("mu", (P, 512), F32)), **stack(ACT["mact"][0], ACT["mhid"][0], ("mrows", (64, 1024), BF)),
21	        **stack(ACT["mpart"][0], ACT["y1T"][0], ("sq2", (P, 8, 64), BF), ("mixT", (P, 8, 64), BF))}
22	ACT_END = ACT["y1T"][0] + 1024
23	PLAN = {**KEEP, **MLP, **OUT, **IN, **ATT, **ACT, **LATE}
~~~

The sizes of the tiles before mix sum to 27156 bytes, more than the 24832 bytes of the enlarged ACT from the same BASE, so the send source stays apart. Banks 0, 4, 5 and 6 are written again by later stages. Who else waits on dn, up, hd or su, clears early tiles, or imports FT, load or regions, and what does src/common/exchange.py import?

~~~text
$ grep -rnE 'RING =|GOT =|GOT, |import .*(FT|load\b|Physical|W[0-3])|memset|memzero|wait_ge\((k\.)?s\.(dn|hd|up|su|pt|gt|ga|s_part|s_x1|s_h2|s_mpart|s_y|xm)\b|DIE|HALF|ARMS|\.mv\b' src
src/gte/turn.py:59:            nc.vector.memset(c.pick[32 * q : 32 * q + 32, j : j + 1], float(q % 2 == j))
src/gte/config.py:6:HALF_TOK = 40
src/gte/mlp.py:31:    act.wait_ge(s.dn, 1)
src/gte/mlp.py:41:    dve.wait_ge(s.su, 1)
src/gte/mlp.py:42:    dve.wait_ge(s.dn, 2)
src/gte/mlp.py:47:    k.nc.gpsimd.wait_ge(s.pt, 1)
src/gte/plan.py:1:from src.common.arena import ACTS, ACTS_END, KB, LAND, W0, W1, W2, W3, stack
src/gte/loads.py:2:from src.common.stream import by_row, load, pieces
src/gte/qkv.py:84:    pool.memset(g.v[:, :, :, 64:65], 1.0).then_inc(s.ones, 1)
src/gte/qkv.py:88:        k.nc.gpsimd.memset(w[:].rearrange("p t b (x h d) -> p t b x h d", x=2, h=2)[:, :, 1, :, 1], 0.0)
src/gte/qkv.py:89:    k.nc.gpsimd.memset(g.diag[:, 7, :], 0.0)
src/gte/qkv.py:90:    k.nc.gpsimd.memset(g.pT[:, :, :, 320:384], 1.0)
src/ernie/mlp.py:5:from src.ernie.config import FT
src/ernie/mlp.py:41:    k.nc.gpsimd.memset(k.e.x2A[:, 1:8, :], 0.0).then_inc(k.s.ones, 1)
src/ernie/mlp.py:42:    k.nc.gpsimd.memset(k.e.parts[:, 1:8, :], 0.0).then_inc(k.s.ones, 1)
src/ernie/plan.py:1:from src.common.arena import ACTS_END, END, KB, W0, W1, W3, stack
src/ernie/loads.py:2:from src.common.stream import by_row, load, pieces
src/moonl/mlp.py:27:    act.wait_ge(s.dn, 3)
src/moonl/mlp.py:40:    dve.wait_ge(s.su, 2)
src/moonl/mlp.py:41:    dve.wait_ge(s.dn, 4)
src/moonl/mlp.py:47:    k.nc.gpsimd.wait_ge(k.s.pt, 2)
src/moonl/attn.py:29:            last = nc.tensor.matmul(bank_v(h)[:, qb], m.mpT[:, h, b, 128 * (qb - b) : 128 * (qb - b) + 128], m.mv[:, b, h, :], start=b == 0 and qb == 0, stop=b == BLOCKS - 1)
src/moonl/plan.py:1:from src.common.arena import ACTS, ACTS_END, END, KB, LAND, LAND_END, W0, W1, W2, W3, stack
src/moonl/lift.py:40:    dve.tensor_copy(m.mv[:, :, :, 0:64], k.bank.f32(2, 512).rearrange("p (b h e) -> p b h e", b=4, h=2)).then_inc(s.vv, 1)
src/moonl/lift.py:43:    pool.memset(m.mv[:, :, :, 64:65], 1.0).then_inc(s.ones, 1)
src/moonl/loads.py:2:from src.common.stream import by_row, load, pieces
src/moonl/oproj.py:16:    pe.wait_ge(s.xm, GOT)
src/schedule.py:4:from src.common.exchange import FIRST_GOT, SENT
src/common/mlp.py:6:        pe.wait_ge(s.hd, g0 + g - 1)
src/common/mlp.py:16:    act.wait_ge(s.gt, g0 + g + 1)
src/common/mlp.py:18:        act.wait_ge(s.hd, g0 + g - 1)
src/common/mlp.py:24:    dve.wait_ge(s.up, g0 + g + 1)
src/common/mlp.py:25:    dve.wait_ge(s.ga, g0 + g + 1)
src/common/mlp.py:33:            pe.wait_ge(s.hd, g0 + g + 1)
src/common/consts.py:46:    nc.gpsimd.memset(c.b_rows[:], 0.0)
src/common/consts.py:47:    nc.gpsimd.memset(c.zero[:], 0.0)
src/common/consts.py:48:    nc.gpsimd.memset(c.eps[:, 0:1], 1e-5)
src/common/consts.py:49:    nc.gpsimd.memset(c.eps[:, 1:2], 1e-6)
src/common/consts.py:50:    nc.gpsimd.memset(c.ones[:], 1.0).then_inc(s.ones, 1)
src/common/exchange.py:1:from concourse.replica_groups import PhysicalAddress, get_dma_mask_from_physical, get_hbm_peer, logical_to_physical_core_id
(52 lines in all)
~~~

In src/ernie/attn.py the tensor engine waits on s.er 3 (line 10) before it uses bank 5, but the y1T read of bank 4 is now the last vector read of the MLP banks. Which banks does the query and key stage of src/ernie/qkv.py write, and which semaphore orders it after that read?

~~~text
$ cat -n src/ernie/qkv.py | sed -n '1,60p'
1	from src.common.consts import col
2	from src.common.exchange import GOT
3	from src.common.isa import ACT, ALU, cast, spread
4	from src.common.norms import act_rstd
5	from src.common.stream import landed
6	def act(k):
7	    act, e, s = k.nc.scalar, k.e, k.s
8	    act.wait_ge(s.y3, 1)
9	    act.wait_ge(s.xy, GOT)
10	    act.activation(e.esq[:], e.x6[:], ACT.Square).then_inc(s.nq, 1)
11	    act.wait_ge(s.ns, 7)
12	    act_rstd(k, k.bank.f32(0, 6), 1024, k.c.eps[:, 1:2], 4, e.ers[:])
13	def pe(k):
14	    pe, e, s = k.nc.tensor, k.e, k.s
15	    pe.wait_ge(s.nq, 5)
16	    for t in range(8):
17	        last = pe.matmul(k.bank.f32(0, 6).rearrange("p (s n) -> p s n", s=2), k.c.ones[:], e.esq[:, :, t, :], start=t == 0, stop=t == 7)
18	    last.then_inc(s.ns, 1)
19	    for name in ("ewk", "ewv", "ewq"):
20	        landed(k, pe, name)
21	    pe.wait_ge(s.no, 6)
22	    ps = k.bank.f32(1, 60).rearrange("p (j s n) -> p j s n", j=10, s=2)
23	    for j in range(10):
24	        w, first = ((e.ewq, 128 * j), (e.ewk, 0), (e.ewv, 0))[max(0, j - 7)]
25	        for t in range(8):
26	            last = pe.matmul(ps[:, j], w[:, t, first : first + 128], e.eh6[:, :, t, :], start=t == 0, stop=t == 7)
27	    last.then_inc(s.eq, 1)
28	    pe.wait_ge(s.er, 1)
29	    pe.matmul(k.bank.f32(2, 54), k.c.swap_f[:], e.qk[:, 0:9].rearrange("p j n -> p (j n)"), start=True, stop=True).then_inc(s.erp, 1)
30	def dve(k):
31	    dve, e, s = k.nc.vector, k.e, k.s
32	    dve.wait_ge(s.y3, 1)
33	    dve.wait_ge(s.xy, GOT)
34	    dve.tensor_tensor(e.exg[:], e.x6[:], spread(cast(col(k, "ernie_g_a"), 3), 1, 2), op=ALU.mult).then_inc(s.ng, 1)
35	    dve.wait_ge(s.ng, 5)
36	    dve.wait_ge(s.nr, 5)
37	    dve.tensor_tensor(e.eh6[:], e.exg[:], spread(e.ers[:].rearrange("p (s n) -> p s n", s=2), 2, 8), op=ALU.mult).then_inc(s.no, 1)
38	    dve.wait_ge(s.eq, 1)
39	    dve.tensor_copy(e.qk[:].rearrange("p j n -> p (j n)"), k.bank.f32(1, 60)).then_inc(s.er, 1)
40	    dve.wait_ge(s.er, 1)
41	    dve.tensor_scalar(e.et[:], e.qk[:, 0:9], k.c.ecs[:, 0:1], None, op0=ALU.mult).then_inc(s.er, 1)
42	    dve.wait_ge(s.er, 2)
43	    dve.wait_ge(s.erp, 1)
44	    dve.scalar_tensor_tensor(e.eq6[:].rearrange("p j n -> p (j n)"), k.bank.f32(2, 54), k.c.ecs[:, 1:2], e.et[:].rearrange("p j n -> p (j n)"), op0=ALU.mult, op1=ALU.add).then_inc(s.er, 1)
~~~

The lines of src/ernie/qkv.py answer the bank question: it uses banks 0, 1 and 2, and its vector lines follow the y1T read, so s.er 3 orders bank 5 and later writers. The capped grep did not show RING, the value of GOT or the rest of exchange.py; those stay open. Does the check agree that the change passes?

## Verdict

1. The change splits the MLPs of gte and moonl over four cores and moves weights, banks and gates.
2. Memory: IN of src/gte/plan.py sums to 32000 bytes below 34816. The tiles before the moonl mix source sum to 27156 bytes from BASE, beyond the new ACT end BASE+24832, so the tiles written before its send completes miss it.
3. Loads: stream.py lines 12 to 21 hold later loads at each gate. ewg reaches the old wu and wd only after dn 4, the four down passes. ewo and ewu wait for up 10, which is 6+4 groups. Keys wait for s_lat and vp 4; line 22 of moonl/lift.py increments vp after the lift matmuls.
4. Banks: moonl slots 2 and 3 wait for kev_a 2 and kev_d 2 before banks 6 and 7; key group 4 waits for pt 6, which is 3+3 copies. Bank 4 is read late by y1T; ernie/qkv.py uses banks 0 to 2, and ernie/attn.py waits for er 3, which the vector engine raises after y1T.
5. Remote: xp2 of three peers implies that they received h2. The final pool waits replace the dropped gates.
6. Queue: each gate's needed loads appear issued ahead of it, so no cycle was found.
7. Open: the values of GOT and RING, the routing assert in to_die, the layout of cores and the waits inside norms.py were not read. These weigh most, but they likely hold.

Forecast: passes.

## The check

~~~text
tile_stack_gte_moonl_ernie.py: 43 modules, 1716 lines
Relative error of output 0 in the simulator: 3.685e-03
Relative error of output 1 in the simulator: 6.470e-03
Relative error of output 2 in the simulator: 8.131e-03
1 passed
~~~

## What the pass rests on

The check printed three relative errors below 1e-2 and 1 passed, which agrees with the answer but leaves its reasons unproved. The new wait of src/ernie/keys.py on s.pt 6 stands between the copies of banks 6 and 7 and the key transposes. Does the kernel fail without it?

The wait for s.pt 6 before key group 4 keeps the tensor engine from writing banks 6 and 7 until parts_act has copied moonl slots 2 and 3 out of them; 6 is three first-layer copies plus three moonl copies. The waits on kev_d 2 and kev_a 2 for groups 4 and 5 show that groups 0 to 3 were emptied; the tensor engine already waits for these counts before the down pass of slot 2. Without the wait nothing read orders the scalar engine's copy of bank 6 or 7 before the transposes, so the race detector should report a data race.

~~~diff
--- a/src/ernie/keys.py
+++ b/src/ernie/keys.py
@@ -7,8 +7,6 @@
     pe, e, s = k.nc.tensor, k.e, k.s
     if g == 0:
         landed(k, pe, "kc")
-    if g == 4:
-        pe.wait_ge(s.pt, 6)
     if g >= 2:
         pe.wait_ge(s.kev_a if g % 2 else s.kev_d, g // 2)
     for x, n in enumerate(GROUPS[g]):
~~~

Data race: the race detector should name PSUM bank 6 or 7, a scalar-engine copy in parts_act of src/common/mlp.py against a transpose of src/ernie/keys.py line 13.

~~~text
tile_stack_gte_moonl_ernie.py: 43 modules, 1714 lines
E   concourse.bass_interp.WorkerRaceCondition: Worker process crashed during simulation: 1 (exit code 1), 2 (exit code 1), 3 (exit code 1), 4 (exit code 1), 5 (exit code 1), 6 (exit code 1), 7 (exit code 1), 8 (exit code 1)
E   Worker 1 raised bass_rust.PsumBankConflict: PSUM bank conflict (core 0): PE WRITE(banks) and the earlier Activation READ(banks) both use PSUM bank 6, partitions 0-31, and nothing orders them: the earlier instruction is Activation instruction #103 and engine PE is only synchronized with Activation instructions through #101. Two engines may not access one 2048-byte PSUM bank within the same 32-partition quadrant at the same time, reads included and whether or not their bytes overlap (here partitions 0-127 on Activation and 0-127 on PE): the bank is one single-ported RAM per partition and the hardware does not arbitrate. On trn2 the NEFF runs to completion and NRT reports TRAINIUM_NC_ERROR_TYPE_PSUM_COLLISION (NRT_EXEC_COMPLETED_WITH_ERR, code 1004), a colliding read can return corrupted data and a colliding Activation or DVE write is mostly dropped; measured for every pairing of a PE write, an Activation read or write and a DVE read or write in one block, clean across quadrants and across banks. Order the two with a semaphore wait, or put them on different banks. (neuron-cc's sched
E   Prior Instruction I-8055 : ACT TensorCopy wait:S[dn]>=6 out=[dt.bfloat16@timed_kernel/mpart_203_set+512:[[1536, 128], [1, 512]]] in=[dt.float32@banks_set+3072:[[4096, 128], [1, 512]]]  update:S[pt]++1 layer=timed_kernel
E   Current Instruction I-7357 :  PE Matmult wait:S[kev_d]>=2 out=[dt.bfloat16@banks_set+6144:[[8192, 128], [1, 128]]] in=[dt.bfloat16@timed_kernel/id_95_set:[[128, 128], [1, 128]], dt.bfloat16@timed_kernel/kc_213_set+4096:[[8448, 128], [1, 128]]] start_tensor_calc=True stop_tensor_calc=True is_transpose=True tile_size=(128, 128) tile_position=(0, 0)  layer=timed_kernel
E   Prior READ AP: PhysicalAccessPattern(ap=[[4096, 128], [1, 512]], offset=3072, dtype=dt.float32, dynamic_ap_info=None, memref='banks', memsetref='banks_set', shape_register=None, bass_ap=None)
E   Current WRITE AP: PhysicalAccessPattern(ap=[[8192, 128], [1, 128]], offset=6144, dtype=dt.bfloat16, dynamic_ap_info=None, memref='banks', memsetref='banks_set', shape_register=None, bass_ap=None)
E   Prior Instruction Traceback:
E     File "test_sim_stack_gte_moonl_ernie.py", line 1161, in test_tile_stack_gte_moonl_ernie
E       _rtest()
E     File "test_sim_stack_gte_moonl_ernie.py", line 867, in test_tile_stack_gte_moonl_ernie
E       _ret = tile_stack_gte_moonl_ernie_kernel(tc, ins, outs)
E     File "src/main.py:6, in tile_stack_gte_moonl_ernie_kernel
E       schedule__run(tc, ins, outs)
E     File "src/schedule.py:157, in schedule__run
E       program(k)
E     File "src/schedule.py:119, in schedule__act
E       moonl_mlp__act(k, lambda x: [ernie_keys__take(k, n) for n in ((1, 3), (5, 7))[x]])
E     File "src/moonl/mlp.py:29, in moonl_mlp__act
E       common_mlp__parts_act(k, moonl_config__CFG, m.mpart, 4, 3)
E     File "src/common/mlp.py:49, in common_mlp__parts_act
E       act.copy(part[:, x - 1], k.bank.f32(4 + x, cfg.KT * cfg.TOK)).then_inc(s.pt, 1)
E   Current Instruction Traceback:
E     File "test_sim_stack_gte_moonl_ernie.py", line 1161, in test_tile_stack_gte_moonl_ernie
E       _rtest()
E     File "test_sim_stack_gte_moonl_ernie.py", line 867, in test_tile_stack_gte_moonl_ernie
E       _ret = tile_stack_gte_moonl_ernie_kernel(tc, ins, outs)
E     File "src/main.py:6, in tile_stack_gte_moonl_ernie_kernel
E       schedule__run(tc, ins, outs)
E     File "src/schedule.py:157, in schedule__run
E       program(k)
E     File "src/schedule.py:98, in schedule__pe
E       moonl_mlp__pe(k, lambda x: [ernie_keys__pe(k, n) for n in (range(4), range(4, 9))[x]])
E     File "src/moonl/mlp.py:21, in moonl_mlp__pe
E       between(1)
E     File "src/schedule.py:98, in <lambda>
E       moonl_mlp__pe(k, lambda x: [ernie_keys__pe(k, n) for n in (range(4), range(4, 9))[x]])
E     File "src/ernie/keys.py:13, in ernie_keys__pe
E       last = pe.transpose(ernie_keys__bank(k, g)[:, 128 * x : 128 * x + 128], e.kc[:, n // 11, n % 11, :], k.c.id[:])
E   (The other workers' errors are in this exception's `raised`, and on stderr.)
1 failed
~~~

## Why

In src/ernie/keys.py the tensor engine waits for s.pt 6 before key group 4. parts_act in src/common/mlp.py raises s.pt after each copy, three times in gte and three in moonl, so 6 means that moonl slots 2 and 3 have been copied out of banks 6 and 7. With that wait the changed kernel passed; without it, worker 1 reported PsumBankConflict on bank 6, between the scalar engine's copy in parts_act and a key transpose. The runs do not isolate bank 7, the load gates or the new memory regions.

In both passing versions each key group from 2 on was written to bank 6 or 7 behind a wait for the copy that emptied that bank of the key group two before; where moonl partial sums also used these banks, the run failed once the wait for their copies was removed.

Read before the verdict: src/common/stream.py:1-35, src/schedule.py:28-107, src/ernie/keys.py:1-30, src/gte/plan.py:1-30, src/moonl/plan.py:1-28, src/ernie/qkv.py:1-60.
